# Will this change to a Trainium2 kernel pass its check?

The kernel runs 3 model parts in a row (sana, mpt1b, qwenmoe) on the 8 cores of one Trainium2 chip. It is written with Tile and Bass and kept as a source tree under src/, which a build step joins into one file. The check builds it, runs it in the instruction-level simulator with the race detector on, and compares the outputs with a reference. The source before the change passes.

## The change

~~~diff
--- a/src/schedule.py
+++ b/src/schedule.py
@@ -132,12 +132,14 @@
     turn_qk(2)
     ps[2] = attend.scores(kn, 2)
     columns = [mpt_mlp.sums(kn, i) for i in range(2)]
+    attend.send_mix(kn, 2, attend.turn(kn, 2, ps[2]))
+    kn.ex.settle(1)
     mpt_oproj.project(kn, 0)
     h = norms.second(kn, 0)
     mpt_oproj.send_stats(kn, 0)
-    pts[2] = attend.turn(kn, 2, ps[2])
+    for i, c in enumerate(columns):
+        mpt_mlp.spread_sums(kn, i, c)
     norms.send_second(kn, 0, h)
-    attend.send_mix(kn, 2, pts[2])
     mpt_oproj.project(kn, 1)
     h = norms.second(kn, 1)
     mpt_oproj.send_stats(kn, 1)
@@ -146,9 +148,7 @@
     oproj.send_stats(kn, 3)
     norms.send_second(kn, 1, h)
     up.send_normal(kn, 3, normal)
-    for i, c in enumerate(columns):
-        mpt_mlp.spread_sums(kn, i, c)
-    kn.stream.hold("m_up_sums", 1)
+    kn.stream.hold("o", 3)
     kn.stream.load(early[2:] + late[:2], limit=2048)
     hs = {0: mpt_mlp.up(kn, 0)}
     mpt_oproj.project(kn, 2)
~~~

## Review

The diff moves attend.turn and attend.send_mix for block 2 and the spread_sums loop inside src/schedule.py, adds a settle call and gives a stream hold another event. What does the unchanged schedule hold around these hunks?

~~~text
$ cat -n src/schedule.py | sed -n '60,139p'
60	    for s in range(1, 4):
61	        qs[s] = qkv.queries(kn, s)
62	        if s > 1:
63	            mix.send_mix(kn, s - 2, mix.turn_mix(kn, mixes[s - 2]))
64	        rows.spread(range(s + 1, s + 2))
65	        mixes[s - 1] = mix.mix(kn, s - 1, qkv.turn_queries(kn, qs[s - 1]))
66	    mix.send_mix(kn, 2, mix.turn_mix(kn, mixes[2]))
67	    mixes[3] = mix.mix(kn, 3, qkv.turn_queries(kn, qs[3]))
68	    weights = mpt_loads.qkv(kn)
69	    kn.stream.load(weights[:2])
70	    kn.stream.hold("q", 3)
71	    kn.stream.load(weights[2:])
72	    h = None
73	    for s in range(3):
74	        oproj.project_out(kn, s)
75	        if s:
76	            up.send_normal(kn, s - 1, h)
77	        else:
78	            last = mix.turn_mix(kn, mixes[3], "mix3")
79	        h = up.scaled(kn, s)
80	        oproj.send_stats(kn, s)
81	    columns = up.sums(kn)
82	    up.send_normal(kn, 2, h)
83	    up.spread_sums(kn, columns)
84	    for s in range(3):
85	        hidden = up.up(kn, s)
86	        if s:
87	            up.send_hidden(kn, s - 1, h)
88	        h = hidden
89	    columns = {"q": mpt_qkv.sums(kn, "q")}
90	    up.send_hidden(kn, 2, h)
91	    columns["k"] = mpt_qkv.sums(kn, "k")
92	    for s in range(3):
93	        down.down(kn, s)
94	        if s:
95	            norms.send_first(kn, s - 1, h)
96	        h = norms.first(kn, s)
97	        down.send_stats(kn, s)
98	    columns["v"] = mpt_qkv.sums(kn, "v")
99	    norms.send_first(kn, 2, h)
100	    down.send_rows(kn, (0,))
101	    for n, c in columns.items():
102	        mpt_qkv.spread_sums(kn, n, c)
103	    return last
104	def mpt1b(kn, last):
105	    mpt_qkv.prepare(kn)
106	    mpt_oproj.prepare(kn)
107	    qk, ps, pts = {}, {}, {}
108	    def turn_qk(s):
109	        mpt_qkv.turn_qk(kn, s, qk[s])
110	    kn.stream.hold("m_sums", "v")
111	    kn.stream.load(mpt_loads.output(kn) + mpt_loads.up(kn), limit=4096)
112	    accs = mpt_qkv.begin(kn, 0)
113	    mpt_qkv.moments(kn, 0)
114	    qk[0] = mpt_qkv.finish(kn, 0, accs)
115	    attend.slope_rows(kn)
116	    mpt_qkv.moments(kn, 1)
117	    accs = mpt_qkv.begin(kn, 1, lambda: turn_qk(0))
118	    ps[0] = attend.scores(kn, 0)
119	    qk[1] = mpt_qkv.finish(kn, 1, accs)
120	    mpt_qkv.moments(kn, 2)
121	    pts[0] = attend.turn(kn, 0, ps[0])
122	    accs = mpt_qkv.begin(kn, 2, lambda: turn_qk(1))
123	    attend.send_mix(kn, 0, pts[0])
124	    early, late = mpt_loads.down(kn)
125	    kn.stream.hold("m_mix", 0)
126	    kn.stream.load(early[:2], limit=2048)
127	    ps[1] = attend.scores(kn, 1)
128	    qk[2] = mpt_qkv.finish(kn, 2, accs)
129	    pts[1] = attend.turn(kn, 1, ps[1])
130	    attend.send_mix(kn, 1, pts[1])
131	    mix.send_mix(kn, 3, last)
132	    turn_qk(2)
133	    ps[2] = attend.scores(kn, 2)
134	    columns = [mpt_mlp.sums(kn, i) for i in range(2)]
135	    mpt_oproj.project(kn, 0)
136	    h = norms.second(kn, 0)
137	    mpt_oproj.send_stats(kn, 0)
138	    pts[2] = attend.turn(kn, 2, ps[2])
139	    norms.send_second(kn, 0, h)
~~~

In lines 60 to 139, mix.send_mix(kn, 3, last) stands at line 131 and attend.send_mix(kn, 1, pts[1]) at line 130. What follows line 139, where the remaining hunk and its stream hold lie?

~~~text
$ cat -n src/schedule.py | sed -n '136,215p'
136	    h = norms.second(kn, 0)
137	    mpt_oproj.send_stats(kn, 0)
138	    pts[2] = attend.turn(kn, 2, ps[2])
139	    norms.send_second(kn, 0, h)
140	    attend.send_mix(kn, 2, pts[2])
141	    mpt_oproj.project(kn, 1)
142	    h = norms.second(kn, 1)
143	    mpt_oproj.send_stats(kn, 1)
144	    oproj.project_out(kn, 3)
145	    normal = up.scaled(kn, 3)
146	    oproj.send_stats(kn, 3)
147	    norms.send_second(kn, 1, h)
148	    up.send_normal(kn, 3, normal)
149	    for i, c in enumerate(columns):
150	        mpt_mlp.spread_sums(kn, i, c)
151	    kn.stream.hold("m_up_sums", 1)
152	    kn.stream.load(early[2:] + late[:2], limit=2048)
153	    hs = {0: mpt_mlp.up(kn, 0)}
154	    mpt_oproj.project(kn, 2)
155	    h = norms.second(kn, 2)
156	    mpt_oproj.send_stats(kn, 2)
157	    hidden = up.up(kn, 3)
158	    norms.send_second(kn, 2, h)
159	    hs[1] = mpt_mlp.up(kn, 1, lambda: mpt_mlp.turn_hidden(kn, 0, hs[0]))
160	    up.send_hidden(kn, 3, hidden)
161	    kn.stream.load(late[2:], limit=4096)
162	    kn.stream.load((keys.load(kn, i) for i in range(3)), limit=2048)
163	    kn.stream.load(q_loads.small(kn))
164	    kn.stream.load(q_loads.qkv(kn), limit=2048)
165	    mpt_mlp.down(kn, 0)
166	    down.send_rows(kn, (1, 2))
167	    mpt_mlp.turn_hidden(kn, 1, hs[1])
168	    kn.ex.settle(1)
169	    for i in range(3):
170	        keys.turn(kn, i)
171	    kn.stream.load((keys.load(kn, i) for i in range(3, 6)), limit=2048)
172	    mpt_mlp.down(kn, 1)
173	    q_qkv.prepare(kn)
174	    down.down(kn, 3)
175	    kn.stream.load([q_loads.values(kn, 0)], limit=2048)
176	    for s in range(3):
177	        down.store(kn, s)
178	def last(kn):
179	    hidden = mpt_mlp.up(kn, 2)
180	    out.reduce(kn, 0)
181	    normal = q_norm.normal(kn)
182	    keys.turn(kn, 3)
183	    q_norm.send_normal(kn, normal)
184	    down.send_rows(kn, (3,))
185	    out.send_rows(kn, (0,))
186	    keys.turn(kn, 4)
187	    mpt_mlp.turn_hidden(kn, 2, hidden)
188	    keys.turn(kn, 5)
189	    kn.stream.load((keys.load(kn, i) for i in range(6, 8)), limit=2048)
190	    kn.stream.hold("arrived", "q_h", 0)
191	    kn.stream.load([q_loads.values(kn, 1)], limit=2048)
192	    kn.stream.load(q_loads.output(kn), limit=4096)
193	    down.store(kn, 3)
194	    out.store(kn, 0)
195	    mpt_mlp.down(kn, 2, stop=1536)
196	    products = q_qkv.project(kn)
197	    q_qkv.scale(kn, *products)
198	    for i in range(6, keys.CHUNKS):
199	        keys.turn(kn, i, "act")
200	    q_qkv.rotate(kn)
201	    out.reduce(kn, 1)
202	    q_attend.columns(kn)
203	    scores = q_attend.rows(kn)
204	    out.send_rows(kn, (1,))
205	    q_attend.softmax(kn, scores)
206	    mpt_mlp.down(kn, 2, start=1536)
207	    q_attend.values(kn)
208	    q_oproj.project(kn)
209	    sums = q_oproj.begin(kn)
210	    kn.stream.hold("arrived", "part", 2)
211	    out.store(kn, 1)
212	    out.reduce(kn, 2)
213	    out.send_rows(kn, (2,))
214	    out.store(kn, 2)
215	    q_oproj.finish(kn, sums)
~~~

The diff inserts kn.ex.settle(1), while lines 60 to 139 of src/schedule.py print no settle. Where is settle defined, and which other lines of src call it?

~~~text
$ grep -rnE 'settle|class Exchange|\.hold\(|def hold|stream\.load\(' src
src/mpt1b/mlp.py:37:        kn.ex.settle(2)
src/schedule.py:69:    kn.stream.load(weights[:2])
src/schedule.py:70:    kn.stream.hold("q", 3)
src/schedule.py:71:    kn.stream.load(weights[2:])
src/schedule.py:110:    kn.stream.hold("m_sums", "v")
src/schedule.py:111:    kn.stream.load(mpt_loads.output(kn) + mpt_loads.up(kn), limit=4096)
src/schedule.py:125:    kn.stream.hold("m_mix", 0)
src/schedule.py:126:    kn.stream.load(early[:2], limit=2048)
src/schedule.py:151:    kn.stream.hold("m_up_sums", 1)
src/schedule.py:152:    kn.stream.load(early[2:] + late[:2], limit=2048)
src/schedule.py:161:    kn.stream.load(late[2:], limit=4096)
src/schedule.py:162:    kn.stream.load((keys.load(kn, i) for i in range(3)), limit=2048)
src/schedule.py:163:    kn.stream.load(q_loads.small(kn))
src/schedule.py:164:    kn.stream.load(q_loads.qkv(kn), limit=2048)
src/schedule.py:168:    kn.ex.settle(1)
src/schedule.py:171:    kn.stream.load((keys.load(kn, i) for i in range(3, 6)), limit=2048)
src/schedule.py:175:    kn.stream.load([q_loads.values(kn, 0)], limit=2048)
src/schedule.py:189:    kn.stream.load((keys.load(kn, i) for i in range(6, 8)), limit=2048)
src/schedule.py:190:    kn.stream.hold("arrived", "q_h", 0)
src/schedule.py:191:    kn.stream.load([q_loads.values(kn, 1)], limit=2048)
src/schedule.py:192:    kn.stream.load(q_loads.output(kn), limit=4096)
src/schedule.py:210:    kn.stream.hold("arrived", "part", 2)
src/schedule.py:220:        kn.ex.settle_direct()
src/schedule.py:221:        kn.ex.settle()
src/common/rank0.py:10:    ex.settle_direct()
src/common/stream.py:30:    def hold(self, *event):
src/common/order.py:3:def hold(kn, engine, event, reason):
src/common/exchange.py:5:class Exchange:
src/common/exchange.py:15:        self.settle(DEPTH - 1)
src/common/exchange.py:30:    def settle_direct(self):
src/common/exchange.py:35:    def settle(self, leave=0):
~~~

Line 168 of src/schedule.py keeps a settle(1), and src/common/exchange.py defines settle(leave) at line 35 and calls it with DEPTH - 1 at line 15. What does each exchange keep pending, and which waits does settle emit?

~~~text
$ cat -n src/common/exchange.py | sed -n '1,75p'
1	from collections import deque
2	from src.common.base import GROUPS
3	DEPTH = 6
4	TO_RANK0 = 7
5	class Exchange:
6	    def __init__(self, kn, stack, sets, shared):
7	        self.kept = kn.kept
8	        self.cc = stack.enter_context(kn.tc.collective(replica_groups=GROUPS, sems=DEPTH + 1 + TO_RANK0 + sets, shared_outs=shared))
9	        self.ring = deque(self.cc.sems[:DEPTH])
10	        self.direct = self.cc.sems[DEPTH]
11	        self.to_rank0, self.landing = list(self.cc.sems[DEPTH + 1 :][:TO_RANK0]), deque(self.cc.sems[DEPTH + 1 + TO_RANK0 :])
12	        self.sets, self.leaving, self.on_direct = {}, deque(), None
13	        self.sent = kn.nc.gpsimd.remote_dma_broadcast_local_sem_inc
14	    def open(self, key):
15	        self.settle(DEPTH - 1)
16	        one = self.sets[key] = {"landed": self.landing[0], "left": self.ring[0], "due": 0, "sources": []}
17	        self.ring.rotate(-1)
18	        self.landing.rotate(-1)
19	        self.leaving.append(one)
20	        return one
21	    def send(self, key, dst, src, pattern, sizes=None, spread="repeat"):
22	        one = self.sets.get(key) or self.open(key)
23	        one["due"] += self.cc.remote_dma_broadcast_einops(
24	            dst, src, remote_sem=one["landed"], local_sem=one["left"], sizes=sizes, **{spread: pattern}
25	        )
26	        one["sources"].append(src)
27	    def arrived(self, key, buffers):
28	        mark = self.cc.wait_inc(self.sets[key]["landed"], self.sets[key]["due"], acquire=buffers)
29	        self.kept["event", "arrived", *key] = mark
30	    def settle_direct(self):
31	        if self.on_direct:
32	            n, sources = self.on_direct
33	            self.cc.wait_inc(self.direct, n, acquire_for_writing=sources, block_collective=True)
34	            self.on_direct = None
35	    def settle(self, leave=0):
36	        while len(self.leaving) > leave:
37	            one = self.leaving.popleft()
38	            n = self.sent * len(one["sources"])
39	            self.cc.wait_inc(one["left"], n, acquire_for_writing=one["sources"], block_collective=True)
~~~

Lines 14 to 20 of src/common/exchange.py give each key the next landing and ring semaphores in order of opening, and settle waits for the local completion of the oldest. The reordering therefore shifts the landing assignment of keys, and reuse could meet other increments. Which keys are opened, and how many sets exist?

~~~text
$ grep -rnE 'ex\.(send|open|arrived)|Exchange\(|sets ?=|SETS|spread_sums|\.sums\(|"event"|order\.hold|import .*hold' src
src/mpt1b/mlp.py:11:    return late_mean.sums(kn, kn["m_g_m_col"], [P] * KT, [kn["mpt_up"][k][:, at] for k in range(KT)])
src/mpt1b/mlp.py:12:def spread_sums(kn, i, columns):
src/mpt1b/mlp.py:14:    kn.kept["event", "m_up_sums", i] = late_mean.spread(kn, out[:, i * HALF : (i + 1) * HALF], columns, 0, "act", parts=1)
src/mpt1b/mlp.py:23:            kn.kept["event", "m_up", s] = last
src/mpt1b/mlp.py:47:    kn.ex.send(("part", s), got, part[:].rearrange("p (r c) -> p r c", c=COLS), "R p S c -> S p R c", spread="rearrange")
src/mpt1b/mlp.py:48:    kn.ex.arrived(("part", s), [got])
src/mpt1b/attend.py:40:            kn.kept["event", "m_mix", s] = kn.nc.tensor.matmul(acc[:, h, :], lhsT=v, rhs=pt[:, r, :], start=r == 0, stop=r == s)
src/mpt1b/qkv.py:13:    kn.kept["event", "m_begin", s] = multiply(kn, s, accs, range(KT // 4, KT // 2))
src/mpt1b/qkv.py:23:    kn.kept["event", "m_qkv", s] = multiply(kn, s, accs, range(KT // 2, KT))
src/mpt1b/qkv.py:36:    return late_mean.sums(kn, kn["m_g_a_col"], [P] * KT, weights)
src/mpt1b/qkv.py:37:def spread_sums(kn, n, columns):
src/mpt1b/qkv.py:39:    kn.kept["event", "m_sums", n] = late_mean.spread(kn, out[:, "qkv".index(n), :], columns, 0, "act")
src/mpt1b/oproj.py:11:    kn.kept["event", "m_o", s] = accumulate(kn, [kn["g0"][:, s, k, :] for k in range(KT)], [(acc[:], [w[k] for k in range(KT)])])
src/main.py:10:SETS = 20
src/main.py:29:        kn.ex = Exchange(kn, stack, SETS, [kn[t][:] for t in ("g0", "g1", "stats", "q_ht")] + [kn[t][:, :] for t in ("y0", "y1_rows")])
src/sana/mix.py:12:    kn.kept["event", "mix", s] = one
src/sana/project.py:6:    kn.kept["event", name, s] = accumulate(kn, [buf[0:n, s, k, :] for k, n in enumerate(rows)], [(acc[:], [w[k][0:n] for k, n in enumerate(rows)])])
src/sana/up.py:21:    return late_mean.sums(kn, vec, [P] * 16 + [96, 97], [kn["sana_wup"][k] for k in range(18)])
src/sana/up.py:22:def spread_sums(kn, columns):
src/sana/up.py:25:        kn.kept["event", "up_sums", of] = late_mean.spread(kn, out[:], columns, v, "act")
src/sana/qkv.py:45:    kn.kept["event", "q", s] = accumulate(kn, operands(kn, s, ks), [(pq[:], weights(kn, "q", ks))])
src/schedule.py:81:    columns = up.sums(kn)
src/schedule.py:83:    up.spread_sums(kn, columns)
src/schedule.py:89:    columns = {"q": mpt_qkv.sums(kn, "q")}
src/schedule.py:91:    columns["k"] = mpt_qkv.sums(kn, "k")
src/schedule.py:98:    columns["v"] = mpt_qkv.sums(kn, "v")
src/schedule.py:102:        mpt_qkv.spread_sums(kn, n, c)
src/schedule.py:134:    columns = [mpt_mlp.sums(kn, i) for i in range(2)]
src/schedule.py:150:        mpt_mlp.spread_sums(kn, i, c)
src/common/norm.py:7:    kn.ex.send(key, dst, st[rows, :], "R p c -> S p R c")
src/common/norm.py:8:    kn.ex.arrived(key, [dst])
src/common/stream.py:2:from src.common.order import hold
src/common/stream.py:31:        hold(self.kn, self.nc.sync, self.kn[("event", *event)], "loads keep clear of the exchange")
src/common/columns.py:11:        kn.ex.send(key, done[0], cols[:, 0:blocks, :], SPREAD, sizes={"q": spread})
src/common/columns.py:14:        kn.ex.send(key, done[0], cols[:, 0:blocks, :], MAIN)
src/common/columns.py:17:        kn.ex.send(key, done[1], cols[0:tail, blocks, :], TAIL, sizes={"a": 2})
src/common/columns.py:18:    kn.ex.arrived(key, done)
src/common/exchange.py:29:        self.kept["event", "arrived", *key] = mark
~~~

The keys pass through src/common/norm.py, src/common/columns.py and src/mpt1b/mlp.py, and SETS is 20 at src/main.py:10. Line 40 of src/mpt1b/attend.py keeps event m_mix. What do turn and send_mix in attend.py read, allocate and write, given that both move ahead of mpt_oproj.project for block 0?

~~~text
$ cat -n src/mpt1b/attend.py | sed -n '1,60p'
1	from src.common import softmax, transpose
2	from src.common.base import BF16, F32, P
3	from src.common.columns import send
4	from src.mpt1b.config import HEADS, SLOTS
5	ROWS = 33
6	def slope_loads(kn):
7	    slope = kn.keep("slope", [ROWS, HEADS], BF16)
8	    kn.nc.gpsimd.memset(slope[:], 0.0)
9	    return [(slope, [(slope[p : p + 1, :], kn.ins["mpt1b_slope"][:].unsqueeze(0)) for p in (0, 32)])]
10	def prepare(kn):
11	    place = kn.keep("place", [ROWS, SLOTS, P], BF16)
12	    kn.nc.gpsimd.memset(place[:], 0.0)
13	    for p, pattern in ((0, [[0, SLOTS], [1, P]]), (32, [[P, SLOTS], [0, P]])):
14	        kn.nc.gpsimd.iota(place[p : p + 1, :, :], pattern=pattern, base=0, channel_multiplier=0, allow_small_or_imprecise_dtypes=True)
15	def slope_rows(kn):
16	    row = kn.keep("slope_row", [ROWS, HEADS, P], BF16)
17	    kn.nc.vector.tensor_copy(out=row[:], in_=kn["slope"][:].unsqueeze(2).to_broadcast([ROWS, HEADS, P]))
18	def scores(kn, s):
19	    nc, n, pairs = kn.nc, (s + 1) * P, []
20	    for h in range(HEADS):
21	        sc = kn.psum("aux", [P, n], F32)
22	        nc.tensor.matmul(sc[:], lhsT=kn["m_qt", s][:, h, :], rhs=kn["m_kt"][:, h, 0:n], start=True, stop=False)
23	        nc.tensor.matmul(sc[:], lhsT=kn["slope_row"][:, h, :], rhs=kn["place"][:].rearrange("p a b -> p (a b)")[:, 0:n], start=False, stop=False)
24	        nc.tensor.matmul(sc[:, n - P : n], lhsT=kn.const.ident[:], rhs=kn.const.causal[:], start=False, stop=True)
25	        pairs.append((kn.tile("m_p", [P, n], BF16)[:], sc[:]))
26	    softmax.rows(kn, pairs)
27	    return [p for p, _ in pairs]
28	def turn(kn, s, ps):
29	    out = []
30	    for h, p in enumerate(ps):
31	        turned, pt = transpose.blocks(kn, p, s + 1), kn.tile("m_pt", [P, s + 1, P], BF16)
32	        kn.evac.copy(pt[:], turned[:], ("act", "dve")[h])
33	        out.append(pt)
34	    return out
35	def send_mix(kn, s, pts):
36	    acc, mix = kn.psum("acc", [P, HEADS, P], F32), kn.tile("m_cols", [P, HEADS, P], BF16)
37	    for h, pt in enumerate(pts):
38	        for r in range(s + 1):
39	            v = kn["m_v"][:, r, h * P : (h + 1) * P]
40	            kn.kept["event", "m_mix", s] = kn.nc.tensor.matmul(acc[:, h, :], lhsT=v, rhs=pt[:, r, :], start=r == 0, stop=r == s)
41	    kn.evac.copy(mix[:], acc[:], "act")
42	    send(kn, ("m_mix", s), kn["g0"][:, s], mix)
~~~

Line 42 of src/mpt1b/attend.py sends key ("m_mix", s) into kn["g0"][:, s], and line 11 of src/mpt1b/oproj.py reads g0. For slot s of g0 and g1, which other senders and readers exist?

~~~text
$ grep -rnE 'g0|g1"|"g[01]|plan\.|send\(kn|stats\(kn|PLAN|BUFFER|BUF|y0' src
src/mpt1b/mlp.py:18:    lhs = [kn["g1"][:, s, k, :] for k in range(KT)]
src/mpt1b/mlp.py:50:    return kn["g0"][:, s, 0:16, :].rearrange("p (r c) t -> p r (c t)", c=2)
src/mpt1b/attend.py:42:    send(kn, ("m_mix", s), kn["g0"][:, s], mix)
src/mpt1b/qkv.py:17:    return accumulate(kn, [kn["g1"][:, s, k, :] for k in ks], outs, first=ks[0] == 0, last=ks[-1] == KT - 1)
src/mpt1b/out.py:13:    return kn["g1"][0:FIRST, 0, 0:16, :].rearrange("p k t -> p (k t)")
src/mpt1b/out.py:23:    rank0.send(kn, parts, done)
src/mpt1b/norms.py:19:    send(kn, (to, s), kn["g1"][:, s], turn(kn, h, "m_cols", 2, "act", ways=2), spread=16)
src/mpt1b/oproj.py:11:    kn.kept["event", "m_o", s] = accumulate(kn, [kn["g0"][:, s, k, :] for k in range(KT)], [(acc[:], [w[k] for k in range(KT)])])
src/mpt1b/oproj.py:14:def send_stats(kn, s):
src/mpt1b/oproj.py:15:    norm.send_stats(kn, ("m_x2", s), kn["m_x2", s][:])
src/main.py:21:        kn.keep("g0", [P, 4, 20, P], BF16)
src/main.py:22:        kn.keep("g1", [P, 4, 20, P], BF16)
src/main.py:27:        for name, out in (("y0", outs[0]), ("y1_rows", outs[1])):
src/main.py:29:        kn.ex = Exchange(kn, stack, SETS, [kn[t][:] for t in ("g0", "g1", "stats", "q_ht")] + [kn[t][:, :] for t in ("y0", "y1_rows")])
src/qwenmoe/norm.py:8:    norm.send_stats(kn, ("q_x", 0), y[:], TOKENS)
src/qwenmoe/norm.py:15:    send(kn, ("q_h", 0), kn["q_ht"], out, spread=16)
src/qwenmoe/scratch.py:4:    "qkv": ("g1", 0, (128, 6, 16), F32), "split": ("g1", 384, (128, 2, 64), BF16), "direct": ("g1", 640, (128, 64), F32),
src/qwenmoe/scratch.py:5:    "turned": ("g1", 896, (128, 4, 16), F32), "q": ("g1", 1152, (128, 32), BF16), "product": ("g1", 1216, (128, 32), F32),
src/qwenmoe/scratch.py:6:    "product2": ("g1", 1344, (128, 2, 32), BF16), "scores2": ("g1", 1472, (128, 2, 2, 32), BF16), "pt": ("g1", 1728, (128, 2, 32), BF16),
src/qwenmoe/scratch.py:7:    "mix": ("g1", 1856, (128, 2, 16), BF16), "fresh": ("g1", 1920, (128, 32), F32), "small": ("g1", 2048, (32, 4), F32),
src/qwenmoe/scratch.py:8:    "scale2": ("g1", 2080, (16, 2), BF16), "part": ("g0", 0, (16, 2048), BF16), "rows": ("g1", 0, (16, 2048), BF16),
src/qwenmoe/oproj.py:15:    rank0.send(kn, [(lambda r: got[SEQS * r : SEQS * (r + 1), :], part)], [got])
src/qwenmoe/oproj.py:17:    return kn["g0"][:, 0, 0:16, :].rearrange("p k t -> p (k t)")
src/sana/down.py:7:    kn.nc.gpsimd.memset(kn["g0"][96:P, :, HID_KT - 1, :], 1.0)
src/sana/down.py:9:    acc = project(kn, "down", kn["g0"], kn["sana_wdown"], s, [HID_P] * (HID_KT - 1) + [HID_P + 1])
src/sana/down.py:12:def send_stats(kn, s):
src/sana/down.py:13:    norm.send_stats(kn, ("x3", s), kn["x3"][:, s, 0:256])
src/sana/down.py:17:        rows, x3 = kn["y0"][SLOTS[s] : SLOTS[s] + P, :], kn["x3"][:, s, :]
src/sana/down.py:21:    rank0.send(kn, parts, done)
src/sana/down.py:24:    rank0.store(kn, kn.outs[0][at, :], kn["y0"][at, :])
src/sana/mix.py:25:    send(kn, ("mix", s), kn["g0"][:, s], cols, spread=16)
src/sana/up.py:33:    send(kn, ("h2", s), kn["g1"][:, s], turn(kn, h, "cols", 3, "act", ways=2), tail=TAIL, spread=16)
src/sana/up.py:35:    acc = project(kn, "up", kn["g1"], kn["sana_wup"], s, [P] * 16 + [96, 96])
src/sana/up.py:42:    send(kn, ("hid", s), kn["g0"][:, s], turn(kn, h[:, 0:COLS], "cols", 4, "dve", ways=4), spread=HID_P // 8)
src/sana/qkv.py:15:    return [kn["g1"][0 : k_rows(k), s, k, :] for k in ks]
src/sana/ln1.py:20:        kn.nc.gpsimd.memset(kn["g1"][p : p + 1, :, KT - 1, :], 1.0)
src/sana/ln1.py:40:    nc, vec, dst = kn.nc, kn["ln1_vec"], kn["g1"]
src/sana/oproj.py:17:    acc = project(kn, "o", kn["g0"], kn["sana_wo"], s, [P] * KT)
src/sana/oproj.py:20:def send_stats(kn, s):
src/sana/oproj.py:21:    norm.send_stats(kn, ("x2", s), kn["res", s][:])
(52 lines in all)
~~~

Slot 2 of g0 is sent by mix, hid, m_mix and part, and m_cols carries both m_mix and the second normal, while cols carries h2 and hid in src/sana/up.py. What does a plan module in src/sana hold?

~~~text
$ cat -n src/sana/plan.py | sed -n '1,60p'
1	W = 280 * 18 * 2
2	QKV = 288 * 18 * 2
3	PLACES = {
4	    "sana_wk": ("r1", 0, 1), "sana_wv": ("r1", QKV, 1), "sana_wq": ("r1", 2 * QKV, 1),
5	    "sana_wo": ("r2", 0, 1), "sana_wup": ("r2", W, 1), "sana_wdown": ("r2", 2 * W, 1),
6	    "sana_k": ("b", 0, 1), "sana_v": ("b", 2304, 1), "cols": ("kt", 8832, 7),
7	    "sana_qt": ("b", 5120, 2), "state": ("b", 6656, 1), "key_sum": ("b", 7424, 1), "den": ("b", 7456, 2), "scaled": ("kt", 7680, 1),
8	    "xn": ("r3", 0, 4), "res": ("c", 0, 1), "x3": ("c", 4480, 1),
9	    "rows0": ("c", 6720, 1), "rows1": ("c", 7488, 1), "rows2": ("c", 8256, 1), "rows3": ("c", 9024, 1), "rows4": ("c", 9792, 1),
10	    "mix3": ("a", 0, 1), "own_rows": ("a", 4096, 1), "keep_last": ("b", 8672, 1), "sana_g_m": ("d", 0, 1), "gb_m_col": ("con", 3712, 1),
11	    "ln1_mv": ("kt", 16000, 1), "ln1_sum": ("con", 1568, 3), "ln1_square": ("kt", 8832, 1), "sana_mv": ("kt", 16032, 4), "up_g": ("kt", 5120, 1), "up_b": ("kt", 6240, 1), "b_o": ("kt", 2240, 1),
12	}
~~~

src/sana/plan.py places cols in region kt at 8832 with 7 buffers. Which places and counts do the remaining tables give to m_cols, m_p, m_pt, mpt_down weights and other users of region kt?

~~~text
$ grep -rnE '"m_[a-z_0-9]+": \(|"mpt_[a-z]+": \(|"kt"|"r2"|def (tile|keep|psum|place)|"aux"|"acc": ' src
src/mpt1b/plan.py:4:    "mpt_up": ("r1", 0, 1), "mpt_down0": ("x", 0, 1), "mpt_down1": ("r2", 0, 1),
src/mpt1b/plan.py:5:    "m_qk": ("b", 0, 2), "m_v": ("b", 2048, 1), "m_kt": ("b", 3584, 1), "m_qt": ("b", 5120, 3), "m_p": ("b", 6656, 4), "m_pt": ("b", 9728, 2),
src/mpt1b/plan.py:6:    "m_hid": ("b", 0, 2), "m_hid_t": ("b", 4096, 2), "m_part": ("r4", 0, 2),
src/mpt1b/plan.py:7:    "m_x2": ("c", 0, 1), "y1": ("b", 9728, 3), "m_rows": ("kt", 4096, 2), "m_cols": ("kt", 0, 7),
src/mpt1b/plan.py:9:    "m_max": ("con", 3264, 4), "m_sum": ("con", 3392, 4), "m_rstd": ("d", 576, 10), "late_mv": ("con", 3520, 6), "m_g_a_col": ("con", 3840, 1), "m_g_m_col": ("con", 3872, 1), "m_up_g": ("a", 0, 1),
src/mpt1b/plan.py:10:    "qkv_g": ("a", 1024, 1), "m_free": ("a", 4096, 2), "m_rq": ("con", 1568, 3), "gains": ("d", 1152, 1),
src/mpt1b/attend.py:21:        sc = kn.psum("aux", [P, n], F32)
src/mpt1b/out.py:7:    acc, got = kn.psum("aux", [P, COLS], F32), received(kn, s)
src/main.py:17:def tile_stack_sana_mpt1b_qwenmoe_kernel(tc, ins, outs):
src/qwenmoe/plan.py:4:    "key_t": ("kt", 0, 1), "k_raw": ("a", 2048, 3), "values": ("r2", 16384, 1), "q_ht": ("st", 2112, 1),
src/qwenmoe/attend.py:15:    pe, sc = kn.nc.tensor, kn.psum("aux", [PAIRS, PAST + 1], F32)
src/qwenmoe/attend.py:34:    ps, new = kn.psum("tp", [P, 2, PAIRS], BF16), kn.psum("aux", [P, PAIRS], F32)
src/qwenmoe/qkv.py:23:    r, two, by = norm.scale(kn), scratch.view(kn, "scale2"), kn.psum("aux", [P, SEQS], F32)
src/qwenmoe/qkv.py:38:    dve, vec, two, ps = kn.nc.vector, kn["q_vec"], scratch.view(kn, "split"), kn.psum("aux", [P, 2 * HEADS * SEQS], F32)
src/qwenmoe/keys.py:15:    raw, ps = kn["k_raw", i], kn.psum("tp" if engine == "act" else "aux", [P, STEP, P], BF16)
src/sana/mix.py:6:    ps = kn.psum("aux", [P, HW + 16], F32)
src/sana/state.py:8:    ps = kn.psum("aux", [P, 3, 132], F32)
src/sana/plan.py:5:    "sana_wo": ("r2", 0, 1), "sana_wup": ("r2", W, 1), "sana_wdown": ("r2", 2 * W, 1),
src/sana/plan.py:6:    "sana_k": ("b", 0, 1), "sana_v": ("b", 2304, 1), "cols": ("kt", 8832, 7),
src/sana/plan.py:7:    "sana_qt": ("b", 5120, 2), "state": ("b", 6656, 1), "key_sum": ("b", 7424, 1), "den": ("b", 7456, 2), "scaled": ("kt", 7680, 1),
src/sana/plan.py:11:    "ln1_mv": ("kt", 16000, 1), "ln1_sum": ("con", 1568, 3), "ln1_square": ("kt", 8832, 1), "sana_mv": ("kt", 16032, 4), "up_g": ("kt", 5120, 1), "up_b": ("kt", 6240, 1), "b_o": ("kt", 2240, 1),
src/common/arena.py:12:    def tile(self, name, shape, dtype, part=None, at=0):
src/common/arena.py:19:    def psum(self, tag, shape, dtype):
src/common/rows.py:23:            ps = kn.psum("aux", [P, b - a], F32)
src/common/late_mean.py:11:    ps, out = kn.psum("aux", shape, F32), kn.tile("sum_cols", [P, 2, *shape[1:]], BF16)
src/common/late_mean.py:25:    ps = kn.psum("aux", list(out.shape), F32)
src/common/kernel.py:11:    def keep(self, name, shape, dtype, slot=None):
src/memory.py:8:    "kt": 16384,
src/memory.py:11:    "r2": 32768,
src/memory.py:28:BANKS = {"acc": (0, 4), "tp": (4, 2), "aux": (6, 2)}
src/build.py:181:    def place(name):
~~~

The tables put m_cols in kt at 0 with 7 buffers, cols at 8832 with 7, mpt_down1 in r2 at 0 over sana_wo, and sums use PSUM tag aux. Where do the out tile of spread_sums at src/mpt1b/mlp.py:12 and its readers lie?

~~~text
$ cat -n src/mpt1b/mlp.py | sed -n '1,52p'
1	from functools import partial
2	from src.common import late_mean, transpose
3	from src.common.base import ACTF, BF16, F32, P
4	from src.common.matmul import accumulate
5	from src.mpt1b import norms
6	from src.mpt1b.config import COLS, D, KT, UP
7	from src.mpt1b.loads import down_tile
8	HALF = 512
9	def sums(kn, i):
10	    at = slice(i * HALF, (i + 1) * HALF)
11	    return late_mean.sums(kn, kn["m_g_m_col"], [P] * KT, [kn["mpt_up"][k][:, at] for k in range(KT)])
12	def spread_sums(kn, i, columns):
13	    out = kn["m_up_g"] if i else kn.keep("m_up_g", [P, UP], BF16)
14	    kn.kept["event", "m_up_sums", i] = late_mean.spread(kn, out[:, i * HALF : (i + 1) * HALF], columns, 0, "act", parts=1)
15	def up(kn, s, between=lambda: None):
16	    halves = [kn.psum("acc", [P, HALF], F32) for _ in range(UP // HALF)]
17	    w, h, g = kn["mpt_up"], kn.tile("m_hid", [P, UP], BF16), kn["m_up_g"]
18	    lhs = [kn["g1"][:, s, k, :] for k in range(KT)]
19	    for i, acc in enumerate(halves):
20	        at = slice(i * HALF, (i + 1) * HALF)
21	        last = accumulate(kn, lhs, [(acc[:], [w[k][:, at] for k in range(KT)])])
22	        if i == 0:
23	            kn.kept["event", "m_up", s] = last
24	            mean, r = norms.moments(kn, "m_x2", s)
25	            between()
26	        late_mean.without_mean(kn, acc[:], acc[:], mean, g[:, at])
27	        kn.nc.scalar.activation(out=h[:, at], in_=acc[:], func=ACTF.Gelu_apprx_tanh, scale=r)
28	    return h
29	def turn_hidden(kn, s, h):
30	    ps = transpose.blocks(kn, h, UP // P)
31	    ht = kn.keep("m_hid_t", [P, UP // P, P], BF16, slot=s)
32	    for i, e in enumerate(("dve", "act")):
33	        kn.evac.copy(ht[:, 4 * i : 4 * i + 4, :], ps[:, 4 * i : 4 * i + 4, :], e)
34	def down(kn, s, start=0, stop=D):
35	    ht, jobs, ks = kn["m_hid_t", s], [], range(UP // P)
36	    if s == 2 and start == 0:
37	        kn.ex.settle(2)
38	    part = kn["m_part", s] if start else kn.keep("m_part", [P, D], BF16, slot=s)
39	    for c in range(start, stop, HALF):
40	        engine, at = ("dve", "act")[c // HALF % 2], slice(c, c + HALF)
41	        copy = partial(kn.evac.copy, part[:, at], engine=engine)
42	        jobs.append((kn.psum("acc", [P, HALF], F32), [ht[:, k, :] for k in ks], [down_tile(kn, k)[:, at] for k in ks], ((engine, lambda acc, copy=copy: copy(acc[:])),)))
43	    kn.pipeline.run(jobs, [ht, *kn["mpt_down0"].tiles, *kn["mpt_down1"].tiles], [part])
44	    if stop < D:
45	        return
46	    got = received(kn, s)
47	    kn.ex.send(("part", s), got, part[:].rearrange("p (r c) -> p r c", c=COLS), "R p S c -> S p R c", spread="rearrange")
48	    kn.ex.arrived(("part", s), [got])
49	def received(kn, s):
50	    return kn["g0"][:, s, 0:16, :].rearrange("p (r c) t -> p r (c t)", c=2)
~~~

The lines show spread_sums keeping m_up_g (plan: region a, offset 0), and mlp.up reading it later. With the stream hold moved to event ("o", 3), which tiles share regions a and x and the statistics memory?

~~~text
$ grep -rnE '\("(a|x|st)", [0-9]|"m_stats|"stats"|^    "(a|b|c|d|x|st)": |kn\["(mix3|qkv_g|own_rows)"|"sum_cols"|add_dep|project\(kn, "o"|def (hold|down|early|load)|"m_up_g"' src
src/mpt1b/mlp.py:13:    out = kn["m_up_g"] if i else kn.keep("m_up_g", [P, UP], BF16)
src/mpt1b/mlp.py:17:    w, h, g = kn["mpt_up"], kn.tile("m_hid", [P, UP], BF16), kn["m_up_g"]
src/mpt1b/mlp.py:34:def down(kn, s, start=0, stop=D):
src/mpt1b/plan.py:4:    "mpt_up": ("r1", 0, 1), "mpt_down0": ("x", 0, 1), "mpt_down1": ("r2", 0, 1),
src/mpt1b/plan.py:9:    "m_max": ("con", 3264, 4), "m_sum": ("con", 3392, 4), "m_rstd": ("d", 576, 10), "late_mv": ("con", 3520, 6), "m_g_a_col": ("con", 3840, 1), "m_g_m_col": ("con", 3872, 1), "m_up_g": ("a", 0, 1),
src/mpt1b/plan.py:10:    "qkv_g": ("a", 1024, 1), "m_free": ("a", 4096, 2), "m_rq": ("con", 1568, 3), "gains": ("d", 1152, 1),
src/mpt1b/loads.py:9:    def loads(a, b, t):
src/mpt1b/loads.py:21:def down(kn):
src/mpt1b/loads.py:26:def down_tile(kn, k):
src/mpt1b/qkv.py:25:    g, qk, v = kn["qkv_g"], kn.tile("m_qk", [P, 2 * COLS], BF16), kn["m_v"][:, s, :]
src/main.py:25:        kn.keep("stats", [P, 11, 8, 6], F32)
src/main.py:29:        kn.ex = Exchange(kn, stack, SETS, [kn[t][:] for t in ("g0", "g1", "stats", "q_ht")] + [kn[t][:, :] for t in ("y0", "y1_rows")])
src/qwenmoe/plan.py:4:    "key_t": ("kt", 0, 1), "k_raw": ("a", 2048, 3), "values": ("r2", 16384, 1), "q_ht": ("st", 2112, 1),
src/qwenmoe/keys.py:9:def load(kn, i):
src/sana/down.py:8:def down(kn, s):
src/sana/plan.py:10:    "mix3": ("a", 0, 1), "own_rows": ("a", 4096, 1), "keep_last": ("b", 8672, 1), "sana_g_m": ("d", 0, 1), "gb_m_col": ("con", 3712, 1),
src/sana/loads.py:11:        def loads(i, j, t, w=w, b=b, body=body):
src/sana/loads.py:20:    def loads(i, j, t):
src/sana/loads.py:25:def down(kn, cuts=(0, HID_KT)):
src/sana/loads.py:27:    def loads(i, j, t):
src/sana/loads.py:36:    def loads(i, j, t):
src/sana/ln1.py:7:def load(kn, s):
src/sana/oproj.py:17:    acc = project(kn, "o", kn["g0"], kn["sana_wo"], s, [P] * KT)
src/common/norm.py:6:    dst = kn["stats"][0:n, kn.stat_slot(key)]
src/common/norm.py:19:    return moments(kn, kn["stats"][0:n, kn.stat_slot(key)].rearrange("p r c -> p (r c)"), n)
src/common/norm.py:21:    kn.nc.vector.bn_aggr(out=out, in_=kn["stats"][:, kn.stat_slot(key)].rearrange("p r c -> p (r c)"))
src/common/stream.py:12:    def load(self, pieces, queue=None, limit=LONG, depth=RING):
src/common/stream.py:30:    def hold(self, *event):
src/common/order.py:3:def hold(kn, engine, event, reason):
src/common/rows.py:10:    def load(self, rank):
src/common/vectors.py:2:def loads(kn, name, rows):
src/common/late_mean.py:11:    ps, out = kn.psum("aux", shape, F32), kn.tile("sum_cols", [P, 2, *shape[1:]], BF16)
src/memory.py:7:    "x": 17920,
src/memory.py:9:    "st": 2624,
src/memory.py:15:    "a": 8192,
src/memory.py:16:    "b": 11264,
src/memory.py:17:    "c": 10560,
src/memory.py:18:    "d": 2688,
src/memory.py:21:    "g0": ("g0", 0, 1), "g1": ("g1", 0, 1), "x": ("x", 0, 1), "stats": ("st", 0, 1),
src/memory.py:25:    "sum_cols": ("con", 1664, 3), "stat_out": ("d", 896, 8), "mean_var": ("con", 1760, 4), "rstd": ("con", 1888, 2),
(41 lines in all)
~~~

The grep listed region a (8192) with mix3 and m_up_g at 0, and sana_wo read by project(kn, "o", ...); it did not show the body of order.hold. How does src/common/order.py at line 3 turn the kept event into an order on the sync engine, and can moving it close a cycle?

~~~text
$ cat -n src/common/order.py | sed -n '1,30p'
1	from concourse import mybir
2	WAIT = mybir.DependencyInfo(mybir.DependencyClass.Sync, mybir.DependencyReason.DATA)
3	def hold(kn, engine, event, reason):
4	    kn.tc.add_manual_dep(engine.nop().ins, event.ins.name, WAIT, reason=reason)
5	def free(kn, later, earlier, reason):
6	    kn.tc.declare_no_dep(later.ins, earlier.ins, reason=reason)
~~~

src/common/order.py lines 3 to 4 show that hold adds one dependency from a nop on the sync engine to an instruction already emitted, so the moved hold closes no cycle by itself.

## Verdict

1. The change sends m_mix 2 before mpt_oproj.project 0, adds settle(1), spreads the m_up sums earlier, and holds the loads on ("o", 3) instead of ("m_up_sums", 1).
2. Source slots: m_cols has 7 buffers (mpt1b/plan.py:7). The block 2 mix and second normal 0 exchange places. exchange.py:35-39 waits for the oldest local completions first, so settle(1) only brings waits forward; its wait concerns local completion.
3. Landing semaphores: SETS is 20 and exchange.py:16-18 rotates them in opening order. The change permutes the keys m_mix 2, m_x2 0 and m_h2 0 over three adjacent places; their former users likely date from the sana phase, and their waits precede. The 20 places are unchanged.
4. g0 slot 2: m_mix 2 overwrites hid 2. It needs mpt_qkv block 2, which reads g1 slot 2 (mpt1b/qkv.py:17), likely filled by normals sent after down 2. That order is the same as before.
5. m_up_g lies over mix3 in region a; mix.send_mix(3) at schedule.py:131 stays ahead of it, and qkv_g is read in finish 2 at line 128.
6. The hold names a matmul kept by sana/project.py:6 at schedule.py:144, before the hold; order.py:4 adds a backward dependency only. mpt_down1 covers sana_wo; its last reader, project_out 3, stays ahead.
7. Weightiest risk: loads meeting sana_wup before up.up(3). The stream and loads code was not read, so this stays open; program order there is unchanged, so a pass is likely.

Forecast: passes.

## The check

~~~text
tile_stack_sana_mpt1b_qwenmoe.py: 52 modules, 1568 lines
Relative error of output 0 in the simulator: 2.700e-03
Relative error of output 1 in the simulator: 4.003e-03
Relative error of output 2 in the simulator: 4.813e-03
1 passed
~~~

## What the pass rests on

The changed kernel passed. The send of m_mix 2 now stands earlier, and its reader needs the arrival wait that the grep showed at src/common/columns.py:18. How is this wait tied to the key and to the destination buffers?

~~~text
$ cat -n src/common/columns.py | sed -n '1,30p'
1	from src.common import transpose
2	from src.common.base import BF16
3	MAIN = "R p c t -> S p (R c) t"
4	SPREAD = "R (q k) c t -> S (R q) (k c) t"
5	TAIL = "R (p a) t -> S (R p) a t"
6	def send(kn, key, dst, cols, tail=0, spread=0):
7	    blocks = cols.shape[1] - (1 if tail else 0)
8	    if spread:
9	        n = blocks * cols.shape[0]
10	        done = [dst[0 : 8 * spread, 0 : n // spread, :]]
11	        kn.ex.send(key, done[0], cols[:, 0:blocks, :], SPREAD, sizes={"q": spread})
12	    else:
13	        done = [dst[:, 0:16, :]]
14	        kn.ex.send(key, done[0], cols[:, 0:blocks, :], MAIN)
15	    if tail:
16	        done.append(dst[0 : 4 * tail, 16:18, :])
17	        kn.ex.send(key, done[1], cols[0:tail, blocks, :], TAIL, sizes={"a": 2})
18	    kn.ex.arrived(key, done)
19	def turn(kn, rows, name, n, engine=None, ways=1):
20	    ps = transpose.blocks(kn, rows, n, ways=ways)
21	    out = kn.tile(name, list(ps.shape), BF16)
22	    kn.evac.copy(out[:], ps[:], engine)
23	    return out
~~~

In the changed src/schedule.py, send_mix for block 2 is followed by settle(1) ahead of project 0. What does lib/concourse/tile.py say of wait_inc with acquire?

~~~text
$ grep -rnE 'acquire_for_writing|def wait_inc|un-?acquired|not acquired|never (waited|acquired)|block_collective' lib/concourse/tile.py
(library or docs, not printed)
~~~

Lines 6 to 18 of src/common/columns.py send a key's columns and then declare their arrival with the destination as acquire. The grep pointed to wait_inc at line 727 of lib/concourse/tile.py. What does it say an acquired buffer's later reads wait for?

~~~text
$ cat -n lib/concourse/tile.py | sed -n '727,806p'
(library or docs, not printed)
~~~

Lines 739 to 742 of lib/concourse/tile.py say that whatever this core afterwards reads from or writes to a buffer that the peers wrote and acquire names comes after the arrivals, and that where such buffers share an SBUF write block, whatever this core later writes into that block comes after them too. Without the marker for the block 2 mix alone, which check reports the reads of mpt_oproj.project 2?

The changed schedule sends the block 2 mix ahead of mpt_oproj.project 0, and what makes its columns safe to use is the arrival wait at src/common/columns.py:18, which names slot 2 of g0 as acquired. It orders the peers' writes ahead of the matmuls of src/mpt1b/oproj.py:11 for block 2. Without it those matmuls have no wait for the peers' columns, so they should race with the remote writes, and the race detector should stop the run with a data race between a remote write and a matmul read of g0.

~~~diff
--- a/src/common/columns.py
+++ b/src/common/columns.py
@@ -15,7 +15,8 @@
     if tail:
         done.append(dst[0 : 4 * tail, 16:18, :])
         kn.ex.send(key, done[1], cols[0:tail, blocks, :], TAIL, sizes={"a": 2})
-    kn.ex.arrived(key, done)
+    if key != ("m_mix", 2):
+        kn.ex.arrived(key, done)
 def turn(kn, rows, name, n, engine=None, ways=1):
     ps = transpose.blocks(kn, rows, n, ways=ways)
     out = kn.tile(name, list(ps.shape), BF16)
~~~

The build should succeed and the run should stop with a RaceCondition on g0 slot 2, likely between a peer's remote write of the block 2 mix and a tensor engine read in mpt_oproj.project for block 2.

~~~text
tile_stack_sana_mpt1b_qwenmoe.py: 52 modules, 1569 lines
E   concourse.bass_interp.WorkerRaceCondition: Worker process crashed during simulation: 1 (exit code 1), 2 (exit code 1), 3 (exit code 1), 4 (exit code 1), 5 (exit code 1), 6 (exit code 1), 7 (exit code 1), 8 (exit code 1)
E   Worker 1 raised bass_rust.RaceCondition: Multi-core race on g0_102: prior op issued by core 0, current op issued by core 0 (detected on core 0)
E   READ(g0_102) without proper synchronization with prior op WRITE(g0_102) that updates collective_15_88 to 18, but this READ only waited on collective_15_88 >= 16.
E   Prior Instruction I-4219 :  PL RemoteDMABroadcastHostgenTriggerAnt wait:S[Activation_88]>=91 out=[dt.bfloat16@g0_102_set+5120:[[10240, 128], [1, 2048]]] in=[dt.bfloat16@m_cols_4210_set:[[256, 128], [1, 256]]] contiguous_bytes=512 remote_sem=131 remote_sem_name=collective_15_88 local_sem_update=SyncUpdate(sync_type='semaphore', id=119, ant_name='collective_3_88', update_mode='sem-add-imm', update_value=16, update_reg=None) src_stride_d=0 src_stride_i=262144 src_stride_j=0 dst_stride_s=512 dst_stride_i=262144 dst_stride_j=0 dim_i=128 dim_j=1 dst_shared=False cce=0 cce_dtype=0 replica_group_size=8 port_peer_only=False  layer=timed_kernel
E   Current Instruction I-8630 :  PE Ldweights in=[dt.bfloat16@g0_102_set+5120:[[10240, 128], [1, 128]]] tile_size=(128, 128) tile_position=(0, 0)  layer=timed_kernel
E   Prior WRITE AP: PhysicalAccessPattern(ap=[[10240, 128], [1, 256]], offset=5120, dtype=dt.bfloat16, dynamic_ap_info=None, memref='g0_102', memsetref='g0_102_set', shape_register=None, bass_ap=None)
E   Current READ AP: PhysicalAccessPattern(ap=[[10240, 128], [1, 128]], offset=5120, dtype=dt.bfloat16, dynamic_ap_info=None, memref='g0_102', memsetref='g0_102_set', shape_register=None, bass_ap=None)
E   Shadow view of prior WRITE:1520
E   Shadow view of current READ:670
E   Prior Instruction Traceback:
E     File "test_sim_stack_sana_mpt1b_qwenmoe.py", line 1161, in test_tile_stack_sana_mpt1b_qwenmoe
E       _rtest()
E     File "test_sim_stack_sana_mpt1b_qwenmoe.py", line 867, in test_tile_stack_sana_mpt1b_qwenmoe
E       _ret = tile_stack_sana_mpt1b_qwenmoe_kernel(tc, ins, outs)
E     File "src/main.py:30, in tile_stack_sana_mpt1b_qwenmoe_kernel
E       schedule__run(kn)
E     File "src/schedule.py:218, in schedule__run
E       schedule__mpt1b(kn, schedule__sana(kn, schedule__head(kn)))
E     File "src/schedule.py:135, in schedule__mpt1b
E       mpt1b_attend__send_mix(kn, 2, mpt1b_attend__turn(kn, 2, ps[2]))
E     File "src/mpt1b/attend.py:42, in mpt1b_attend__send_mix
E       common_columns__send(kn, ("m_mix", s), kn["g0"][:, s], mix)
E     File "src/common/columns.py:14, in common_columns__send
E       kn.ex.send(key, done[0], cols[:, 0:blocks, :], common_columns__MAIN)
E     File "src/common/exchange.py:23, in send
E       one["due"] += self.cc.remote_dma_broadcast_einops(
E     File "concourse/tile.py", line 989, in remote_dma_broadcast_einops
E     File "concourse/bass.py", line 830, in remote_dma_broadcast_einops
E   Current Instruction Traceback:
E     File "test_sim_stack_sana_mpt1b_qwenmoe.py", line 1161, in test_tile_stack_sana_mpt1b_qwenmoe
E       _rtest()
E     File "test_sim_stack_sana_mpt1b_qwenmoe.py", line 867, in test_tile_stack_sana_mpt1b_qwenmoe
E       _ret = tile_stack_sana_mpt1b_qwenmoe_kernel(tc, ins, outs)
E     File "src/main.py:30, in tile_stack_sana_mpt1b_qwenmoe_kernel
E       schedule__run(kn)
E     File "src/schedule.py:218, in schedule__run
E       schedule__mpt1b(kn, schedule__sana(kn, schedule__head(kn)))
E     File "src/schedule.py:154, in schedule__mpt1b
...
E     File "src/common/matmul.py:5, in common_matmul__accumulate
E       one = kn.nc.tensor.matmul(out, lhsT=l, rhs=w[t], start=first and t == 0, stop=last and t == end)
E   caused by RuntimeError: in instruction I-8630: OpDebugInfo(OpDebugInfoData { op_name: None, tensorizer_id: None, filename: Some("tile_stack_sana_mpt1b_qwenmoe.py"), lineno: Some(131), bass_funcname: Some("common_matmul__accumulate"), kernel_name: Some("test_tile_stack_sana_mpt1b_qwenmoe:timed_kernel"), 
E   (The other workers' errors are in this exception's `raised`, and on stderr.)
1 failed
~~~

## Why

The changed kernel passed with all three outputs compared. The block 2 mix, sent from line 135 of the changed src/schedule.py into slot 2 of g0, is read by the projection at line 154, and the arrival declared at src/common/columns.py:18 orders that read after the write. With the declaration taken away for ("m_mix", 2) alone, the run stopped with a RaceCondition: the Ldweights of g0 had waited only for collective_15_88 >= 16, while the prior broadcast write, in worker 1's message core 0's own, raises it to 18. No run isolates the earlier settle(1), the earlier spread_sums or the hold on ("o", 3), so why those are safe is not shown. In these runs, the block 2 projection held with the mix's arrival declared on g0 and raced without it.

Read before the verdict: src/schedule.py:60-139, src/schedule.py:136-215, src/common/exchange.py:1-75, src/mpt1b/attend.py:1-60, src/sana/plan.py:1-60, src/mpt1b/mlp.py:1-52, src/common/order.py:1-30.
